# Will this change to a Trainium2 kernel pass its check?

The kernel runs 3 model parts in a row (ditl, mixerb, mamba370) on the 8 cores of one Trainium2 chip. It is written with Tile and Bass and kept as a source tree under src/, which a build step joins into one file. The check builds it, runs it in the instruction-level simulator with the race detector on, and compares the outputs with a reference. The source before the change passes.

## The change

~~~diff
--- a/src/ditl/norm_in.py
+++ b/src/ditl/norm_in.py
@@ -1,12 +1,20 @@
 from src.common import norm
 from src.common.types import ACT, BF16, OP, P
-from src.ditl.config import EPS
+from src.ditl.config import D, EPS
 def tile(ctx, m):
     return ctx.sb(f"d.in{m}")[:]
+def stats_on_act(ctx, m):
+    nc, x, mv, part = ctx.nc, tile(ctx, m), ctx.sb("d.mv"), ctx.sb("d.sums")
+    nc.scalar.activation(ctx.sb("d.junk")[:], x, ACT.Identity, accum_out=part[:, 0:1])
+    nc.scalar.mul(part[:, 1:2], part[:, 0:1], -1.0 / D)
+    nc.scalar.activation(ctx.sb("d.junk")[:], x, ACT.Square, bias=part[:, 1:2], accum_out=part[:, 2:3])
+    nc.scalar.mul(mv[:, m, 0:1], part[:, 0:1], 1.0 / D)
+    nc.scalar.mul(mv[:, m, 1:2], part[:, 2:3], 1.0 / D)
 def stats(ctx):
     nc, sb = ctx.nc, ctx.sb
     mv, rs = sb("d.mv"), sb("d.rs")
-    for m in range(4):
+    stats_on_act(ctx, 3)
+    for m in range(3):
         x = tile(ctx, m)
         norm.row_stats(nc, mv[:, m], sb("d.st")[:, m], [x[:, 0:512], x[:, 512:1024]])
     norm.rstd(ctx, rs[:, 0], mv[:, :, 1], EPS)
--- a/src/ditl/out.py
+++ b/src/ditl/out.py
@@ -16,9 +16,8 @@
         for j in range(2):
             nc.tensor.matmul(b[64 * j : 64 * j + 64, :], sb("f.all")[:, 2 * half + a], src[:, a, j], start=False, stop=a == 1)
     return b
-def finish(ctx, half, bank):
+def finish(ctx, half, b):
     nc, y0, x1 = ctx.nc, ctx.sb("d.y0"), ctx.sb("d.x1")
-    b = total(ctx, half, bank)
     for rows in (slice(0, 128),) if half == HIGH else (slice(0, 32), slice(64, 96)):
         nc.vector.tensor_tensor(y0[rows, :], b[rows, :], x1[rows, :], OP.add)
 def send(ctx):
--- a/src/ditl/plan.py
+++ b/src/ditl/plan.py
@@ -31,6 +31,8 @@
         r("d.wdn", (P, 4, 1024), BF16, "start", "m.tok1"),
         r("d.st", (P, 4, 2, 6), F32, "start", "d.norm"),
         r("d.mv", (P, 4, 2), F32, "start", "d.norm"),
+        r("d.sums", (P, 3), F32, "start", "d.norm"),
+        r("d.junk", (P, 1024), BF16, "start", "d.norm"),
         r("d.rs", (P, 2, 4), F32, "start", "d.norm"),
         r("d.hT", (P, 8, 512), BF16, "d.norm", "d.qkv"),
         r("d.qT", (P, 2, 512), BF16, "start", "d.attn"),
--- a/src/mixerb/channel.py
+++ b/src/mixerb/channel.py
@@ -1,7 +1,7 @@
 from src.common import norm, pe
 from src.common.types import ACT, BF16, OP, P
 from src.mixerb.config import COLS, EPS
-HT_BANK, UP_BANKS, DOWN_BANKS, FOLD_BANK = 4, (0, 1, 2, 3), (4, 0), 1
+HT_BANK, UP_BANKS, DOWN_BANKS, FOLD_BANK = 4, (1, 2, 3), (4, 2), 1
 def normalize(ctx, n, x):
     nc, sb = ctx.nc, ctx.sb
     mw, h2 = sb(f"m.mw{n}"), sb(f"m.h2{n}")
--- a/src/schedule.py
+++ b/src/schedule.py
@@ -101,7 +101,7 @@
     mixer_prep.turn(ctx, 0, 6)
     mixer_prep.fold(ctx, 0, 6)
     up.up(ctx, LOW, (0,), (2,))
-    ditl_out.finish(ctx, HIGH, 1)
+    ditl_out.finish(ctx, HIGH, ditl_out.total(ctx, HIGH, 1))
 def mixer(ctx):
     nc, sb, ex = ctx.nc, ctx.sb, ctx.exchange
     x = xb = sb("d.y0")
@@ -113,11 +113,8 @@
             up.up(ctx, LOW, (1,), (2,))
         else:
             down.down(ctx, LOW, ((1, 1),), (2,))
-            for a in range(2):
-                down.send(ctx, LOW, a)
-            ex.arrive("low")
         gather.rows(ctx, f"h{n}", hG, h)
-        ex.arrive(f"h{n}")
+        ex.arrive(f"h{n}", block=n == 1)
         ex.arrive(f"x{n}")
         if n == 0:
             ex.open({
@@ -126,6 +123,9 @@
             })
             up.up(ctx, LOW, (2, 3), (2, 3))
         else:
+            for a in range(2):
+                down.send(ctx, LOW, a)
+            ex.arrive("low")
             mixer_prep.turn(ctx, 1, 4)
             mixer_prep.fold(ctx, 1, 4)
             mamba_prep.weights(ctx)
@@ -141,11 +141,13 @@
             mamba_loads.out(ctx)
             down.down(ctx, LOW, ((0, 0), (0, 1)), (2, 3))
         else:
-            ditl_out.finish(ctx, LOW, 2)
-            ditl_out.send(ctx)
-            warm.fill(ctx, 3)
+            low = ditl_out.total(ctx, LOW, 0)
+            warm.fill(ctx, 4)
         channel.up(ctx, n)
         channel.quarter(ctx, n, banks)
+        if n:
+            ditl_out.finish(ctx, LOW, low)
+            ditl_out.send(ctx)
         channel.down(ctx, n)
         if n:
             nc.scalar.preload_act_table_set("natural_log_exp_and_others")
~~~

## Review

The change moves sends, an arrival, the LOW half of ditl_out and PSUM bank choices. This read of src/schedule.py asks in what order the phases around the mixer stand and which banks each call names.

~~~text
$ cat -n src/schedule.py | sed -n '60,139p'
60	    mod.partial(ctx, 2, 4, nc.scalar.copy)
61	    project.finish()
62	    mod.gather(ctx, 1)
63	    mod.gather(ctx, 2)
64	    ex.arrive("mod1")
65	def ditl_attention(ctx):
66	    nc, sb, ex = ctx.nc, ctx.sb, ctx.exchange
67	    warm.fill(ctx, 3)
68	    scores.maxima(ctx, 0)
69	    scores.maxima(ctx, 1)
70	    scores.exponentials(ctx, 0)
71	    scores.exponentials(ctx, 1)
72	    attend.values(ctx, 0)
73	    attend.values(ctx, 1)
74	    attend.turn(ctx)
75	    attend.send(ctx)
76	    mixer_prep.select(ctx)
77	    mod.state_rows(ctx, 5, sb("d.mod2"))
78	    mod.columns(ctx, 6, sb("d.mod34"), 1)
79	    proj.own_rows(ctx, 3)
80	    mod.all_rows(ctx, (4, 6), sb("d.mod5"))
81	def ditl_feed_forward(ctx):
82	    nc, sb, ex = ctx.nc, ctx.sb, ctx.exchange
83	    ditl_loads.down(ctx, proj.project(ctx))
84	    mixer_loads.down(ctx, 0)
85	    turned = norm_mid.normalize(ctx)
86	    norm_mid.send(ctx, turned, HIGH)
87	    norm_mid.send(ctx, turned, LOW)
88	    vectors.columns(ctx, "s.vec", 6)
89	    mamba_prep.heads(ctx)
90	    nc.scalar.preload_act_table(ACT.Gelu_apprx_tanh)
91	    warm.fill(ctx, 10)
92	    begun = warm.fill(ctx, 1, sb("d.h2G1")[:, 0].rearrange("p k t -> p (k t)"))
93	    up.up(ctx, HIGH, (0, 1, 2, 3), (0, 1, 2, 3))
94	    ditl_out.fold(ctx)
95	    mamba_prep.taps(ctx)
96	    mixer_loads.up(ctx, 1, begun)
97	    down.down(ctx, HIGH, ((0, 0), (0, 1), (1, 0), (1, 1)), (4, 5, 6, 0))
98	    for a in range(2):
99	        down.send(ctx, HIGH, a)
100	    ex.arrive("part1")
101	    mixer_prep.turn(ctx, 0, 6)
102	    mixer_prep.fold(ctx, 0, 6)
103	    up.up(ctx, LOW, (0,), (2,))
104	    ditl_out.finish(ctx, HIGH, 1)
105	def mixer(ctx):
106	    nc, sb, ex = ctx.nc, ctx.sb, ctx.exchange
107	    x = xb = sb("d.y0")
108	    for n in range(2):
109	        hG, xG, h = sb(f"m.hG{n}"), sb(f"m.xG{n}"), sb(f"m.h{n}")
110	        gather.rows(ctx, f"x{n}", xG, xb)
111	        gather.normalize(ctx, n, x)
112	        if n == 0:
113	            up.up(ctx, LOW, (1,), (2,))
114	        else:
115	            down.down(ctx, LOW, ((1, 1),), (2,))
116	            for a in range(2):
117	                down.send(ctx, LOW, a)
118	            ex.arrive("low")
119	        gather.rows(ctx, f"h{n}", hG, h)
120	        ex.arrive(f"h{n}")
121	        ex.arrive(f"x{n}")
122	        if n == 0:
123	            ex.open({
124	                "part0": [sb("m.partG0")], "low": [sb("d.partG0")], "x1": [sb("m.xG1")], "h1": [sb("m.hG1")],
125	                "part1": [sb("m.partG1")], "y0": [sb("d.y0G")], "n": [sb("s.nG")],
126	            })
127	            up.up(ctx, LOW, (2, 3), (2, 3))
128	        else:
129	            mixer_prep.turn(ctx, 1, 4)
130	            mixer_prep.fold(ctx, 1, 4)
131	            mamba_prep.weights(ctx)
132	            warm.fill(ctx, 5, h[:])
133	        begun = warm.fill(ctx, 1, hG[:, 0, 0])
134	        token.up(ctx, n)
135	        banks = token.residual(ctx, n)
136	        token.down(ctx, n, banks)
137	        channel.normalize(ctx, n, banks)
138	        if n == 0:
139	            mixer_loads.down(ctx, 1, begun)
~~~

The lines showed the mixer loop order up to line 139: for n == 1, after gather of x and normalize, LOW down and sends, then gather of h, two arrivals, then token and channel. This read of src/mixerb/channel.py asks which banks channel.up, channel.quarter and channel.down take, and which engines read the banks.

~~~text
$ cat -n src/mixerb/channel.py | sed -n '1,80p'
1	from src.common import norm, pe
2	from src.common.types import ACT, BF16, OP, P
3	from src.mixerb.config import COLS, EPS
4	HT_BANK, UP_BANKS, DOWN_BANKS, FOLD_BANK = 4, (0, 1, 2, 3), (4, 0), 1
5	def normalize(ctx, n, x):
6	    nc, sb = ctx.nc, ctx.sb
7	    mw, h2 = sb(f"m.mw{n}"), sb(f"m.h2{n}")
8	    norm.row_stats(nc, mw, sb(f"m.st{n}"), [b[:, 0:COLS] for b in x])
9	    norm.rstd(ctx, mw[:, 2:3], mw[:, 1:2], EPS)
10	    nc.vector.scalar_tensor_tensor(mw[:, 3:4], mw[:, 0:1], -1.0, mw[:, 2:3], OP.mult, OP.mult)
11	    nc.vector.tensor_scalar(h2[:, 0], x[0][:, 0:COLS], mw[:, 0:1], mw[:, 2:3], OP.subtract, OP.mult)
12	    nc.scalar.activation(h2[:, 1], x[1][:, 0:COLS], ACT.Identity, bias=mw[:, 3:4], scale=mw[:, 2:3])
13	def up(ctx, n):
14	    nc, sb = ctx.nc, ctx.sb
15	    hT, hid = sb(f"m.hT{n}"), sb(f"m.hid{n}")
16	    bank = ctx.bank(HT_BANK, (P, 6, P), BF16, "hT")
17	    for j in range(2):
18	        for b in range(3):
19	            nc.tensor.transpose(bank[:, 3 * j + b], sb(f"m.h2{n}")[:, j, 128 * b : 128 * b + 128], sb("c.ident")[:])
20	    nc.vector.tensor_copy(hT[:, 0:4], bank[:, 0:4])
21	    nc.vector.tensor_copy(hT[:, 4:6], bank[:, 4:6])
22	    def step(f):
23	        def fill(bank):
24	            pairs = [(sb(f"m.wup{n}")[:, 2 * (k % 3) + k // 3, 128 * f : 128 * f + 128], hT[:, k]) for k in range(6)]
25	            return pe.product(nc, bank[:], pairs)
26	        def empty(bank):
27	            return nc.scalar.activation(hid[:, f], bank[:], ACT.Gelu_apprx_tanh, bias=sb(f"m.bup{n}")[:, f : f + 1])
28	        return fill, nc.scalar, empty
29	    banks = [ctx.bank(b, (P, P), name="up") for b in UP_BANKS]
30	    operands = [hT, sb(f"m.wup{n}"), sb(f"m.bup{n}")]
31	    ctx.pipeline.run(f"channel_up{n}", [step(f) for f in range(6)], banks, operands, [(hid, 6)])
32	def quarter(ctx, n, x):
33	    for j in range(2):
34	        ctx.nc.vector.tensor_single_scalar(ctx.sb(f"m.xq{n}")[:, j], x[j][:, 0:COLS], 0.25, OP.mult)
35	def down(ctx, n):
36	    nc, sb = ctx.nc, ctx.sb
37	    hid, xq, parts, partG = sb(f"m.hid{n}"), sb(f"m.xq{n}"), (sb(f"m.part{n}0"), sb(f"m.part{n}1")), sb(f"m.partG{n}")
38	    wdn = sb(f"m.wdn{n}")[:].rearrange("p k (b j n) -> p k j b n", j=2, n=128)
39	    bdn = sb(f"m.bdn{n}")[:].rearrange("p (b j n) -> p j b n", j=2, n=128)
40	    def step(j):
41	        def fill(bank):
42	            nc.tensor.matmul(bank[:, 0:COLS], sb("c.quarter")[:], bdn[:, j], start=True, stop=False)
43	            return pe.product(nc, bank[:, 0:COLS], [(hid[:, f], wdn[:, f, j]) for f in range(6)], first=False)
44	        def empty(bank):
45	            return nc.vector.tensor_tensor(parts[j][:], bank[:, 0:COLS], xq[:, j], OP.add)
46	        return fill, nc.vector, empty
47	    banks = [ctx.bank(b, name="dn") for b in DOWN_BANKS]
48	    operands = [hid, xq, sb(f"m.wdn{n}"), sb(f"m.bdn{n}"), sb("c.quarter")]
49	    ctx.pipeline.run(f"channel_down{n}", [step(j) for j in range(2)], banks, operands, [(parts[0], 1), (parts[1], 2)])
50	    for j in range(2):
51	        ctx.exchange.scatter(f"part{n}", partG[:, j], parts[j][:], "R (S i) c -> S (R i) c")
52	    ctx.exchange.arrive(f"part{n}")
53	def fold(ctx, n):
54	    bank = ctx.bank(FOLD_BANK, name="xx")
55	    for j in range(2):
56	        ctx.nc.tensor.matmul(bank[64 * j : 64 * j + 64, 0:COLS], ctx.sb("f.mix")[:], ctx.sb(f"m.partG{n}")[:, j], start=True, stop=True)
57	    return bank
58	def fold_rows(ctx, n, bank):
59	    out, cols = ctx.bank(bank, name="xr"), ctx.sb(f"m.partG{n}")[:].rearrange("p j (b n) -> p b j n", n=128)
60	    for j, (b, at, width) in enumerate(((slice(0, 2), 0, 512), (slice(2, 3), 0, 256))):
61	        ctx.nc.tensor.matmul(out[64 * j : 64 * j + 64, at : at + width], ctx.sb("f.mix")[:], cols[:, b], start=True, stop=True)
62	    ctx.nc.tensor.matmul(out[64:128, 256:512], ctx.sb("f.mix")[:], cols[:, 0:1], start=True, stop=True)
63	    ctx.nc.scalar.copy(ctx.sb("m.y1r")[:], out[:])
~~~

This read of src/ditl/out.py asks what total, finish, send and fold read and write, on which engine, and which PSUM bank.

~~~text
$ cat -n src/ditl/out.py | sed -n '1,60p'
1	from src.common.types import OP
2	from src.ditl.config import HIGH
3	def fold(ctx):
4	    nc, sb = ctx.nc, ctx.sb
5	    for k in range(4):
6	        nc.vector.tensor_tensor(sb("d.wdn")[:, k], sb("d.wdn")[:, k], sb("d.mod5")[:], OP.mult)
7	    nc.vector.tensor_tensor(sb("d.bdn")[:], sb("d.bdn")[:], sb("d.mod5")[0:1, :], OP.mult)
8	def total(ctx, half, bank):
9	    nc, sb = ctx.nc, ctx.sb
10	    b = ctx.bank(bank, name="ff")
11	    src = sb(f"d.partG{half}")[:].rearrange("p a (b j n) -> p a j b n", j=2, n=128)
12	    bdn = sb("d.bdn")[:].rearrange("p (b j n) -> p j b n", j=2, n=128)
13	    for j in range(2):
14	        nc.tensor.matmul(b[64 * j : 64 * j + 64, :], sb("c.ones")[0:1, 0:64], bdn[:, j], start=True, stop=False)
15	    for a in range(2):
16	        for j in range(2):
17	            nc.tensor.matmul(b[64 * j : 64 * j + 64, :], sb("f.all")[:, 2 * half + a], src[:, a, j], start=False, stop=a == 1)
18	    return b
19	def finish(ctx, half, bank):
20	    nc, y0, x1 = ctx.nc, ctx.sb("d.y0"), ctx.sb("d.x1")
21	    b = total(ctx, half, bank)
22	    for rows in (slice(0, 128),) if half == HIGH else (slice(0, 32), slice(64, 96)):
23	        nc.vector.tensor_tensor(y0[rows, :], b[rows, :], x1[rows, :], OP.add)
24	def send(ctx):
25	    for j in range(2):
26	        ctx.exchange.gather("y0", ctx.sb("d.y0G")[:, :, j, :], ctx.sb("d.y0")[64 * j : 64 * j + 64, :], "R (a i) c -> S (R i) a c", a=4)
27	    ctx.exchange.arrive("y0")
28	def store(ctx):
29	    dst = ctx.outs[0][:, :].rearrange("(a p) (b j n) -> a j p b n", a=4, j=2, n=128)
30	    for a in range(4):
31	        for j in range(2):
32	            ctx.nc.sync.dma_start(out=dst[a, j], in_=ctx.sb("d.y0G")[:, a, j, :].rearrange("p (b n) -> p b n", n=128))
~~~

The three reads answered: total issues TensorE matmuls into the given bank from d.partG, finish adds on VectorE, and channel.down takes bank pairs from DOWN_BANKS. This listing asks which files src/ holds, to locate exchange, pipeline, bank and warm.

~~~text
$ wc -l src/*
    1 src/NAME
  206 src/build.py
   48 src/common/arena.py
   16 src/common/consts.py
   17 src/common/context.py
   26 src/common/exchange.py
   30 src/common/fold.py
   18 src/common/norm.py
    5 src/common/order.py
    5 src/common/pe.py
   25 src/common/pipeline.py
   21 src/common/stream.py
   15 src/common/types.py
   10 src/common/vectors.py
    7 src/common/warm.py
   21 src/ditl/attend.py
   17 src/ditl/config.py
   17 src/ditl/down.py
   44 src/ditl/loads.py
   47 src/ditl/mod.py
   32 src/ditl/norm_in.py
   25 src/ditl/norm_mid.py
   32 src/ditl/out.py
   59 src/ditl/plan.py
   25 src/ditl/proj.py
   25 src/ditl/qkv.py
   18 src/ditl/scores.py
   15 src/ditl/up.py
    5 src/main.py
   13 src/mamba370/config.py
   26 src/mamba370/loads.py
   23 src/mamba370/norm_in.py
   55 src/mamba370/out.py
   45 src/mamba370/plan.py
   36 src/mamba370/prep.py
   31 src/mamba370/proj.py
   48 src/mamba370/scan.py
   25 src/mamba370/steps.py
   63 src/mixerb/channel.py
   12 src/mixerb/config.py
   13 src/mixerb/gather.py
   28 src/mixerb/loads.py
    8 src/mixerb/out.py
   48 src/mixerb/plan.py
   23 src/mixerb/prep.py
   25 src/mixerb/token.py
  200 src/schedule.py
 1554 total
~~~

The listing showed src/common/exchange.py with 26 lines. Hazards to settle: bank 0 shared between LOW totals and channel or warm; order of low against h1 and x1 arrivals; d.sums and d.junk placement. This read asks what arrive does and what block means.

~~~text
$ cat -n src/common/exchange.py | sed -n '1,26p'
1	from src.common.types import CORES
2	GROUP = [list(range(CORES))]
3	class Exchange:
4	    def __init__(self, tc):
5	        self.tc, self.block, self.cc = tc, None, None
6	        self.channels, self.counts = {}, {}
7	    def open(self, channels):
8	        self.close()
9	        outs = [tile[:] for tiles in channels.values() for tile in tiles]
10	        self.block = self.tc.collective(replica_groups=GROUP, shared_outs=outs, sems=len(channels))
11	        self.cc = self.block.__enter__()
12	        self.channels = {name: (self.cc.sems[i], tiles) for i, (name, tiles) in enumerate(channels.items())}
13	        self.counts = dict.fromkeys(channels, 0)
14	    def close(self):
15	        if self.block:
16	            self.block.__exit__(None, None, None)
17	            self.block = self.cc = None
18	    def gather(self, name, dst, src, pattern, **sizes):
19	        self._send(name, dst, src, sizes, repeat=pattern)
20	    def scatter(self, name, dst, src, pattern, **sizes):
21	        self._send(name, dst, src, sizes, rearrange=pattern)
22	    def _send(self, name, dst, src, sizes, **how):
23	        self.counts[name] += self.cc.remote_dma_broadcast_einops(dst, src, remote_sem=self.channels[name][0], sizes=sizes or None, **how)
24	    def arrive(self, name, block=False):
25	        sem, tiles = self.channels[name]
26	        return self.cc.wait_inc(sem, self.counts[name], acquire=[t[:] for t in tiles], block_collective=block)
~~~

exchange.py showed that arrive passes block to wait_inc as block_collective with the channel's count at emission time. This search asks where lib/concourse defines block_collective and wait_inc, to read how the blocked collective orders later sends.

~~~text
$ grep -rnE 'block_collective|def wait_inc|def remote_dma_broadcast_einops|class .*[Cc]ollective' lib/concourse
(library or docs, not printed)
~~~

The search pointed to lib/concourse/tile.py, at lines 716 to 806 among others. This read asks what wait_inc does with block_collective.

~~~text
$ cat -n lib/concourse/tile.py | sed -n '683,762p'
(library or docs, not printed)
~~~

tile.py showed that a blocked wait is executed on Pool and holds later sends of that collective until the count. An open matter is how three banks serve six steps. This read asks how src/common/pipeline.py orders fills and empties.

~~~text
$ cat -n src/common/pipeline.py | sed -n '1,25p'
1	from src.common.types import ENG
2	class Pipeline:
3	    def __init__(self, tc):
4	        self.tc, self.nc = tc, tc.nc
5	        self.filled = tc.alloc_semaphore("pipe_pe")
6	        self.emptied = {ENG.Activation: tc.alloc_semaphore("pipe_act"), ENG.DVE: tc.alloc_semaphore("pipe_dve")}
7	    def run(self, name, steps, banks, operands, outputs):
8	        tally, after = dict.fromkeys(self.emptied, 0), []
9	        for _, engine, _ in steps:
10	            tally[engine.engine] += 1
11	            after.append(dict(tally))
12	        done = {(self.filled, len(steps)): []}
13	        for tile, count in [(t, len(steps)) for t in (*operands, *banks)] + list(outputs):
14	            for engine, value in after[count - 1].items():
15	                if value:
16	                    done.setdefault((self.emptied[engine], value), []).append(tile[:])
17	        with self.tc.tile_critical(name=name, done=done):
18	            for i, (fill, engine, empty) in enumerate(steps):
19	                bank, last = banks[i % len(banks)], i - len(banks)
20	                if last >= 0:
21	                    user = steps[last][1].engine
22	                    self.nc.tensor.wait_ge(self.emptied[user], after[last][user])
23	                fill(bank).then_inc(self.filled, 1)
24	                engine.wait_ge(self.filled, i + 1)
25	                empty(bank).then_inc(self.emptied[engine.engine], 1)
~~~

pipeline.py showed counted waits in each run, in a tile_critical whose done map names semaphores and values. This read asks how src/common/arena.py places tiles and PSUM banks and when it ends their lives.

~~~text
$ cat -n src/common/arena.py | sed -n '1,48p'
1	from src.common.types import F32, P, PSUM, size_of
2	LIMIT = 207 * 1024
3	BANK = 2048
4	class Region:
5	    def __init__(self, name, shape, dtype, first, last):
6	        self.name, self.shape, self.dtype, self.first, self.last = name, list(shape), dtype, first, last
7	        n = size_of(dtype)
8	        for d in shape[1:]:
9	            n *= d
10	        self.bytes = (n + 63) // 64 * 64
11	        self.offset = None
12	def pack(regions, stages):
13	    index = {s: i for i, s in enumerate(stages)}
14	    placed, top = [], 0
15	    for r in sorted(regions, key=lambda r: -r.bytes):
16	        a, b = index[r.first], index[r.last]
17	        assert a <= b, r.name
18	        busy = sorted((q.offset, q.offset + q.bytes) for q in placed if index[q.first] <= b and a <= index[q.last])
19	        at = 0
20	        for lo, hi in busy:
21	            if at + r.bytes <= lo:
22	                break
23	            at = max(at, hi)
24	        r.offset = at
25	        placed.append(r)
26	        top = max(top, at + r.bytes)
27	    assert top <= LIMIT, f"the plan needs {top} bytes of SBUF"
28	    return top
29	class Arena:
30	    def __init__(self, sbuf, psum, regions, stages):
31	        self.sbuf, self.psum = sbuf, psum
32	        self.used = pack(regions, stages)
33	        self.regions = {r.name: r for r in regions}
34	        assert len(self.regions) == len(regions), "two regions with one name"
35	        self.tiles, self.count = {}, 0
36	    def __getitem__(self, name):
37	        if name not in self.tiles:
38	            r = self.regions[name]
39	            self.tiles[name] = self.sbuf.tile(r.shape, r.dtype, name=name.replace(".", "_"), tag=name, offset=r.offset)
40	        return self.tiles[name]
41	    def bank(self, index, shape=(P, 512), dtype=F32, name="bank"):
42	        self.count += 1
43	        tag = f"{name}{self.count}"
44	        return self.psum.tile(list(shape), dtype, name=tag, tag=tag, offset=index * BANK)
45	def open_pools(stack, tc):
46	    sbuf = stack.enter_context(tc.tile_pool(name="arena", bufs=1))
47	    psum = stack.enter_context(tc.tile_pool(name="banks", bufs=1, space=PSUM))
48	    return sbuf, psum
~~~

This search asks, over all of src, which lines take a bank or name a bank constant.

~~~text
$ grep -rnE '\.bank\(|BANK|def fill|def bank|PSUM|psum' src
src/ditl/down.py:7:        def fill(bank):
src/ditl/down.py:13:    banks = [ctx.bank(b, name="down") for b in banks]
src/ditl/proj.py:4:    b, rows = ctx.bank(bank, name="own"), sb("d.rows")[:].rearrange("t (b j n) -> t j b n", j=2, n=128)
src/ditl/proj.py:14:        bank, b = ctx.bank(1 + c, name="o"), slice(2 * c, 2 * c + 2)
src/ditl/norm_in.py:25:    bank = ctx.bank(3 + k % 4, (P, 512), BF16, "xT")
src/ditl/mod.py:9:    b = ctx.bank(bank, name="modp")
src/ditl/mod.py:25:    b = ctx.bank(bank, (P, 2, 8), F32, "modc")
src/ditl/mod.py:34:    b = ctx.bank(bank, name="modr")
src/ditl/mod.py:44:        b, at = ctx.bank(bank, name="modr"), slice(512 * c, 512 * c + 512)
src/ditl/norm_mid.py:11:    banks = [ctx.bank(4 + half, (P, 2, P), BF16, "n2T") for half in range(2)]
src/ditl/up.py:7:        def fill(bank):
src/ditl/up.py:15:    ctx.pipeline.run(f"ff_up{half}{tiles[0]}", steps, [ctx.bank(b, name="up") for b in banks], [h2, wup, vec], [(hid, len(steps))])
src/ditl/scores.py:2:S_BANKS = ((3, 4, 5, 6), (0, 1, 2, 3))
src/ditl/scores.py:3:T_BANKS = ((4, 5, 6, 0), (1, 2, 3, 4))
src/ditl/scores.py:7:        bank = ctx.bank(S_BANKS[h][m], name="s")
src/ditl/scores.py:15:        bank = ctx.bank(T_BANKS[h][n], name="sT")
src/ditl/attend.py:4:    av, recip = ctx.bank(5 + h, (P, 4, 65), F32, "av"), sb("d.recip")[:, h]
src/ditl/attend.py:12:    bank = ctx.bank(0, (P, 4, P), BF16, "mixT")
src/ditl/qkv.py:5:        self.q, self.k, self.v = ctx.bank(0, name="q"), ctx.bank(1, name="k"), ctx.bank(2, (P, 4, P), F32, "v")
src/ditl/out.py:10:    b = ctx.bank(bank, name="ff")
src/mixerb/channel.py:4:HT_BANK, UP_BANKS, DOWN_BANKS, FOLD_BANK = 4, (0, 1, 2, 3), (4, 0), 1
src/mixerb/channel.py:16:    bank = ctx.bank(HT_BANK, (P, 6, P), BF16, "hT")
src/mixerb/channel.py:23:        def fill(bank):
src/mixerb/channel.py:29:    banks = [ctx.bank(b, (P, P), name="up") for b in UP_BANKS]
src/mixerb/channel.py:41:        def fill(bank):
src/mixerb/channel.py:47:    banks = [ctx.bank(b, name="dn") for b in DOWN_BANKS]
src/mixerb/channel.py:54:    bank = ctx.bank(FOLD_BANK, name="xx")
src/mixerb/channel.py:59:    out, cols = ctx.bank(bank, name="xr"), ctx.sb(f"m.partG{n}")[:].rearrange("p j (b n) -> p b j n", n=128)
src/mixerb/token.py:4:U_BANKS, X_BANKS = (0, 1, 2, 3, 4), (5, 6)
src/mixerb/token.py:9:        def fill(bank):
src/mixerb/token.py:14:    banks = [ctx.bank(b, name="tu") for b in U_BANKS]
src/mixerb/token.py:18:    banks = [ctx.bank(b, name="x") for b in X_BANKS]
src/mixerb/prep.py:17:    b = ctx.bank(bank, (P, 6), F32, "bup")
src/schedule.py:16:        sbuf, psum = arena.open_pools(stack, tc)
src/schedule.py:19:        ctx = Ctx(tc, ins, outs, arena.Arena(sbuf, psum, regions, STAGES))
src/common/norm.py:8:    both = ctx.bank(bank, (P, 4), F32, "join")
src/common/warm.py:1:BANK = 7
src/common/warm.py:2:def fill(ctx, count, after=None, cols=512):
src/common/warm.py:3:    bank, ones = ctx.bank(BANK, name="warm"), ctx.sb("c.ones")
src/common/arena.py:1:from src.common.types import F32, P, PSUM, size_of
(71 lines in all)
~~~

arena.py showed that bytes are shared by declared stage, PSUM by bank number, and warm.py names bank 7. Hazard: finish now reads d.x1 and writes d.y0 later than before, while total, which reads d.partG0, stands where the old LOW finish stood. This read asks how long src/ditl/plan.py keeps them.

~~~text
$ cat -n src/ditl/plan.py | sed -n '1,59p'
1	from src.common import vectors
2	from src.common.arena import Region
3	from src.common.types import BF16, F32, P
4	def regions():
5	    r = Region
6	    return vectors.regions("d.vec", 22, "start", "d.norm", "m.ch0") + [
7	        *(r(f"d.in{m}", (P, 1024), BF16, "start", "d.norm") for m in range(4)),
8	        r("d.condb", (P, 1), BF16, "start", "start"),
9	        r("d.cond", (P, 2), F32, "start", "start"),
10	        r("d.sc", (P, 32), BF16, "start", "d.attn"),
11	        r("d.wmod01", (P, 4, 512), BF16, "start", "start"),
12	        r("d.wmod25", (P, 8, 512), BF16, "start", "d.attn"),
13	        r("d.modrow", (P, 3, 512), BF16, "start", "d.attn"),
14	        r("d.modg0", (8, 2048), BF16, "start", "d.norm"),
15	        r("d.modg1", (8, 4096), BF16, "start", "d.ffn"),
16	        r("d.bmod", (1, 2, 1024), BF16, "start", "d.ffn"),
17	        r("d.bmodb", (P, 2, 8), BF16, "start", "d.norm"),
18	        r("d.bmodc", (P, 4, 8), F32, "d.norm", "d.attn"),
19	        r("d.mod01", (P, 16), F32, "d.norm", "d.norm"),
20	        r("d.mod34", (P, 16), F32, "d.attn", "d.proj"),
21	        r("d.mod2", (P, 512), F32, "d.attn", "d.proj"),
22	        r("d.mod5", (P, 1024), BF16, "d.attn", "d.ffn"),
23	        r("d.bv", (1, P), BF16, "start", "d.qkv"),
24	        r("d.bo", (1, 1024), BF16, "start", "d.proj"),
25	        r("d.bdn", (1, 1024), BF16, "start", "m.ch1"),
26	        r("d.wq", (P, 8, P), BF16, "start", "d.qkv"),
27	        r("d.wk", (P, 8, P), BF16, "start", "d.qkv"),
28	        r("d.wv", (P, 8, P), BF16, "start", "d.qkv"),
29	        r("d.wo", (P, 8, 1024), BF16, "start", "d.proj"),
30	        r("d.wup", (P, 8, 512), BF16, "start", "m.ch0"),
31	        r("d.wdn", (P, 4, 1024), BF16, "start", "m.tok1"),
32	        r("d.st", (P, 4, 2, 6), F32, "start", "d.norm"),
33	        r("d.mv", (P, 4, 2), F32, "start", "d.norm"),
34	        r("d.rs", (P, 2, 4), F32, "start", "d.norm"),
35	        r("d.hT", (P, 8, 512), BF16, "d.norm", "d.qkv"),
36	        r("d.qT", (P, 2, 512), BF16, "start", "d.attn"),
37	        r("d.kT", (P, 512), BF16, "d.qkv", "d.attn"),
38	        r("d.v", (P, 4, 2, 65), BF16, "d.qkv", "d.attn"),
39	        r("d.nmax", (P, 8), F32, "d.attn", "d.attn"),
40	        r("d.dmax", (P, 2, 4, P), BF16, "d.attn", "d.attn"),
41	        r("d.pT", (P, 8, 512), BF16, "d.attn", "d.attn"),
42	        r("d.recip", (P, 2, 4), F32, "d.attn", "d.attn"),
43	        r("d.mixn", (P, 4, P), BF16, "d.attn", "d.attn"),
44	        r("d.mixT", (P, 512), BF16, "d.attn", "d.attn"),
45	        r("d.mixG", (P, 8, 64), BF16, "start", "d.proj"),
46	        r("d.rows", (64, 1024), BF16, "start", "d.attn"),
47	        r("d.xown", (P, 512), F32, "d.attn", "d.proj"),
48	        r("d.x1", (P, 512), F32, "d.proj", "m.ch1"),
49	        r("d.st2", (P, 2, 6), F32, "d.proj", "d.proj"),
50	        r("d.mv2", (P, 4), F32, "d.proj", "d.proj"),
51	        r("d.n2", (P, 512), BF16, "d.proj", "d.proj"),
52	        *(r(f"d.n2T{h}", (P, 8, 32), BF16, "d.proj", "d.ffn") for h in range(2)),
53	        *(r(f"d.h2G{h}", (P, 8, 8, 32), BF16, "start", last) for h, last in enumerate(("m.ch0", "d.ffn"))),
54	        *(r(f"d.hid{h}", (P, 4, 256), BF16, "d.ffn", last) for h, last in enumerate(("m.tok1", "d.ffn"))),
55	        *(r(f"d.part{h}{a}", (P, 1024), BF16, "d.ffn", last) for h, last in enumerate(("m.ch1", "d.out")) for a in range(2)),
56	        *(r(f"d.partG{h}", (P, 2, 1024), BF16, "start", last) for h, last in enumerate(("m.ch1", "d.out"))),
57	        r("d.y0", (P, 512), BF16, "d.out", "s.scan"),
58	        r("d.y0G", (P, 4, 2, 512), BF16, "start", "s.scan"),
59	    ]
~~~

plan.py keeps d.x1, d.bdn and d.partG0 to m.ch1 and d.y0 to s.scan. Whether later tiles are opened within m.ch1 depends on stages. This read asks for STAGES and the program order before attention in src/schedule.py.

~~~text
$ cat -n src/schedule.py | sed -n '1,64p'
1	from contextlib import ExitStack
2	from src.common import arena, consts, fold, vectors, warm
3	from src.common.context import Ctx
4	from src.common.types import ACT, ENG
5	from src.ditl.config import HIGH, LOW
6	from src.mamba370.proj import KEY, VAL
7	from src.ditl import attend, config as ditl_config, down, loads as ditl_loads, mod, norm_in, norm_mid, out as ditl_out, plan as ditl_plan, proj, qkv, scores, up
8	from src.mamba370 import config as mamba_config, loads as mamba_loads, norm_in as mamba_norm, out as mamba_out, plan as mamba_plan
9	from src.mamba370 import prep as mamba_prep, proj as mamba_proj, scan, steps
10	from src.mixerb import channel, config as mixer_config, gather, loads as mixer_loads, out as mixer_out, plan as mixer_plan, prep as mixer_prep, token
11	STAGES = ["start", "d.norm", "d.qkv", "d.attn", "d.proj", "d.ffn", "d.out", "m.tok0", "m.ch0", "m.tok1", "m.ch1", "s.proj", "s.scan", "s.out"]
12	def shard_spec():
13	    return {**ditl_config.SPEC, **mixer_config.SPEC, **mamba_config.SPEC}
14	def run(tc, ins, outs):
15	    with ExitStack() as stack:
16	        sbuf, psum = arena.open_pools(stack, tc)
17	        last = STAGES[-1]
18	        regions = consts.regions(last) + fold.regions(last) + ditl_plan.regions() + mixer_plan.regions() + mamba_plan.regions()
19	        ctx = Ctx(tc, ins, outs, arena.Arena(sbuf, psum, regions, STAGES))
20	        stack.enter_context(tc.manual_schedule(engines={ENG.PE, ENG.Activation, ENG.DVE, ENG.Pool, ENG.SP}))
21	        ditl_start(ctx)
22	        ditl_attention(ctx)
23	        ditl_feed_forward(ctx)
24	        mamba(ctx, mixer(ctx))
25	        ctx.exchange.close()
26	def ditl_start(ctx):
27	    nc, sb, ex = ctx.nc, ctx.sb, ctx.exchange
28	    ctx.stream.pid(nc.vector)
29	    ditl_loads.first(ctx)
30	    nc.scalar.preload_act_table(ACT.Exp)
31	    consts.build(ctx)
32	    mamba_prep.constants(ctx)
33	    fold.build(ctx)
34	    mod.silu(ctx)
35	    ex.open({
36	        "mod0": [sb("d.modg0")], "mod1": [sb("d.modg1")], "mix": [sb("d.mixG")], "h21": [sb("d.h2G1")], "h20": [sb("d.h2G0")],
37	        "part1": [sb("d.partG1")], "x0": [sb("m.xG0")], "h0": [sb("m.hG0")],
38	    })
39	    mod.partial(ctx, 0, 0, nc.scalar.copy)
40	    mod.gather(ctx, 0)
41	    ex.arrive("mod0")
42	    ditl_loads.proj(ctx)
43	    ditl_loads.up(ctx)
44	    ctx.stream.burst(mamba_loads.small(ctx) + mixer_loads.small(ctx, 0) + mixer_loads.small(ctx, 1))
45	    mixer_loads.up(ctx, 0)
46	    warm.fill(ctx, 20)
47	    norm_in.stats(ctx)
48	    norm_in.normalize(ctx)
49	    vectors.columns(ctx, "d.vec", 2)
50	    mod.bias(ctx)
51	    mod.columns(ctx, 1, sb("d.mod01"), 0)
52	    project = qkv.Project(ctx)
53	    for k in range(8):
54	        norm_in.transpose(ctx, k)
55	        if k > 2:
56	            project.add(k - 3)
57	    for k in range(5, 8):
58	        project.add(k)
59	    mod.partial(ctx, 1, 3, nc.scalar.copy)
60	    mod.partial(ctx, 2, 4, nc.scalar.copy)
61	    project.finish()
62	    mod.gather(ctx, 1)
63	    mod.gather(ctx, 2)
64	    ex.arrive("mod1")
~~~

schedule.py lines 11 to 20 showed stages and a manual schedule on five engines. This run asks whether the kernel passes with moved sends, reused banks and statistics on ScalarE.

## Verdict

1. The change moves one row tile's statistics to ScalarE, sends low behind an executed h1 wait, and splits ditl_out.total from finish around channel.up and channel.quarter.
2. PSUM: LOW's total now holds bank 0 until finish. The calls between are warm.fill (bank 7, warm.py line 1), channel.up (bank 4 and now 1, 2, 3) and quarter, which reads X_BANKS 5 and 6 (token.py line 4). Bank 0 is therefore not reused before finish.
3. Three banks for six steps: pipeline.py lines 19 to 22 take i modulo the bank count and wait for the earlier empty.
4. SBUF: plan.py keeps d.x1, d.bdn, d.partG0 to m.ch1 and d.y0 to s.scan, so pack keeps m.ch1 tiles off them during the later finish. d.junk and d.sums end at d.norm, after their last use.
5. Waits: schedule.py line 20 fixes program order on five engines. The h1 sends precede the Pool wait and low sends follow it; total waits for low later, so no cycle was found.
6. Open: gather.py, prep.py and Tile's wait on accum_out were not read, and the exact packed top was not computed. The weightiest risk, the Pool wait, likely comes out harmless.

Forecast: passes.

## The check

~~~text
tile_stack_ditl_mixerb_mamba370.py: 44 modules, 1399 lines
Relative error of output 0 in the simulator: 2.566e-03
Relative error of output 1 in the simulator: 4.796e-03
Relative error of output 2 in the simulator: 6.541e-03
1 passed
~~~

## What the pass rests on

The run passed, and bank 0 held by LOW's total through channel.up is the choice in view. This search asks where 02-tile.md says what happens when a new tile takes bytes of one that is used again later in program order.

~~~text
$ grep -rnE 'offset=|released|release_inst|waiting for tile slot|deadlock' docs/trainium-docs/programming-models/02-tile.md
(library or docs, not printed)
~~~

02-tile.md line 48 says, of tiles placed with offset=, that the first write to one is held until the last use of the tiles that were written before it on the same bytes. This read of lines 46 to 70 asks what becomes of an older tile still used after a newer one is written.

~~~text
$ cat -n docs/trainium-docs/programming-models/02-tile.md | sed -n '46,70p'
(library or docs, not printed)
~~~

02-tile.md line 48 gives that rule for tiles placed with offset=, as arena.py line 44 places the banks. A tile first written on the bank of the held LOW total between total and finish would therefore wait for finish. This trial asks what happens when it lies in bank 4, which channel.up takes first.

LOW's total stays live in PSUM bank 0 until ditl_out.finish, which the change moved behind channel.up and channel.quarter. Bank 0 is outside HT_BANK 4. With the total in bank 4, the transposes of channel.up on TensorE need that bank and wait for finish, its last use. finish on VectorE stands in program order behind the hT copies of channel.py lines 20 and 21, which need those transposes. The manual schedule keeps both engine orders, so the waits close a cycle and the build should refuse it.

~~~diff
--- a/src/schedule.py
+++ b/src/schedule.py
@@ -141,7 +141,7 @@
             mamba_loads.out(ctx)
             down.down(ctx, LOW, ((0, 0), (0, 1)), (2, 3))
         else:
-            low = ditl_out.total(ctx, LOW, 0)
+            low = ditl_out.total(ctx, LOW, 4)
             warm.fill(ctx, 4)
         channel.up(ctx, n)
         channel.quarter(ctx, n, banks)
~~~

A deadlock at the build is likely: Tile's scheduler should report that the hT tile in bank 4 waits for a tile slot still held by the LOW total.

~~~text
tile_stack_ditl_mixerb_mamba370.py: 44 modules, 1399 lines
E   concourse.bass_interp.DeadlockException: Deadlock detected!
E   Tile hT102_1473 (needed by I-1474, InstMatmult from src/mixerb/channel.py:19) is waiting for a slot of tag 'hT102' (without tag= or offset=, a tile's tag is its name) of pool 'banks' (bufs=1); live tiles on the bytes of that tag's free slots: ff100_1459.
E   If tiles on the same bytes must be live at the same time, give one of them other bytes, for example with offset= or a larger ring window.
Core 0 deadlocked waiting for tile slot hT102_1473 (space=PSUM, bytes=262144, tag=Some("hT102_banks_98")) in I-1474
(cores stuck: [0]; every core's waits and its program are in check.log)
1 failed
~~~

## Why

In the passing version, ditl_out.total leaves LOW's sum in PSUM bank 0 until ditl_out.finish, which src/schedule.py places after channel.up and channel.quarter. Between total and finish, warm.fill takes bank 7 and channel.up takes banks 4, 1, 2 and 3. With the sum in bank 4, the build ended in a deadlock: hT102, needed by the transpose at src/mixerb/channel.py line 19, waited for a slot while ff100, the sum's tile, was live. The finish that last reads ff100 is written on VectorE behind the copies of lines 20 and 21, which read the results of those transposes. The runs do not isolate the executed h1 wait, the moved low sends or the ScalarE statistics.

In these runs, the kernel passed where no tile was opened on the bank of LOW's sum between total and finish, and the build failed where hT was opened there.

Read before the verdict: src/schedule.py:60-139, src/mixerb/channel.py:1-80, src/ditl/out.py:1-60, src/common/exchange.py:1-26, lib/concourse/tile.py:683-762, src/common/pipeline.py:1-25, src/common/arena.py:1-48, src/ditl/plan.py:1-59, src/schedule.py:1-64.
